# Will this change to a Trainium2 kernel pass its check?

The kernel runs 4 model parts in a row (moonenc, mixerb, ret350, qwenmoe) on the 8 cores of one Trainium2 chip. It is written with Tile and Bass and kept as a source tree under src/, which a build step joins into one file. The check builds it, runs it in the instruction-level simulator with the race detector on, and compares the outputs with a reference. The source before the change passes.

## The change

~~~diff
--- a/src/common/fold.py
+++ b/src/common/fold.py
@@ -5,8 +5,9 @@
         g = gain[:, c : c + 1]
         if c < again:
             other = chunks + c
-            nc.scalar.activation(work, raw[:, other, :], ACT.Copy, scale=gain[:, other : other + 1])
-            nc.vector.scalar_tensor_tensor(w[:, c, :], raw[:, c, :], g, work, op0=ALU.mult, op1=ALU.add)
+            part = work[c % len(work)]
+            nc.scalar.activation(part, raw[:, other, :], ACT.Copy, scale=gain[:, other : other + 1])
+            nc.vector.scalar_tensor_tensor(w[:, c, :], raw[:, c, :], g, part, op0=ALU.mult, op1=ALU.add)
         else:
             nc.vector.tensor_scalar(w[:, c, :], raw[:, c, :], g, None, op0=ALU.mult)
         yield
--- a/src/common/rank0.py
+++ b/src/common/rank0.py
@@ -1,6 +1,32 @@
+from concourse.libnrt import ArmIdentity
+from concourse.replica_groups import get_dma_mask_from_physical
+from src.common.base import CORES, ENGINE
 from src.common.tokens import block_rows, every_row
+NODE = 128
+HOME = {ArmIdentity(i, n=NODE).logical: ArmIdentity(i, n=NODE).pa for i in range(NODE)}
+def route(arm):
+    rank = arm.logical % CORES
+    home = HOME[arm.logical - rank]
+    return rank, home, get_dma_mask_from_physical(arm.pa.phys, home.phys)
+def send(k, slots, mine, every):
+    cc, arrived = k.exchange.cc, k.exchange.free.pop(0)
+    masks = [route(ArmIdentity(i, n=NODE))[2] for i in range(NODE) if ArmIdentity(i, n=NODE).logical in range(1, CORES)]
+    total = sum(m.bit_count() for m in masks)
+    for arm in k.tc.SwitchCoreId([ENGINE.Pool], n=NODE):
+        rank, home, mask = route(arm)
+        if rank:
+            cc.remote_dma(slots[rank], mine, remote_sem=arrived, pid=home.pnc, routing_id=home.rid, dma_engine_mask=mask)
+        else:
+            cc.wait_inc(arrived, total, acquire=[every])
+def on_rank0(k, engines, emit):
+    for arm in k.tc.SwitchCoreId(engines, n=NODE):
+        if arm.logical % CORES == 0:
+            emit()
 def store_rows(k, out, every, mine, first_token, blocks):
-    k.exchange.gather(every, mine, "R p f -> S p R f")
-    for m in range(blocks):
-        k.nc.sync.dma_start(out=every_row(out, m, first_token).rearrange("r a n -> a r n"), in_=every[block_rows(m)])
+    def emit():
+        for m in range(blocks):
+            rows = every_row(out, m, first_token)
+            k.nc.sync.dma_start(out=rows[1:], in_=every[1:, block_rows(m)])
+            k.nc.sync.dma_start(out=rows[0], in_=mine[block_rows(m)])
+    on_rank0(k, [ENGINE.SP], emit)
 
--- a/src/common/stream.py
+++ b/src/common/stream.py
@@ -1,7 +1,7 @@
 from dataclasses import dataclass
 from concourse import mybir
 RING = 6
-DESCRIPTOR = 1024
+DESCRIPTOR = 256
 DMA_INC = 16
 @dataclass(frozen=True)
 class Load:
@@ -9,6 +9,10 @@
     index: tuple
     src: object
     cut: bool = False
+def columns(buf, src, first=slice(None)):
+    n = src.shape[2]
+    parts = [(slice(None), first, slice(a, min(a + DESCRIPTOR, n))) for a in range(0, n, DESCRIPTOR)]
+    return [Load(buf, part, src[part]) for part in parts]
 @dataclass(frozen=True)
 class Group:
     stage: str
--- a/src/mixerb/plan.py
+++ b/src/mixerb/plan.py
@@ -1,11 +1,11 @@
 from src.common.arena import Buf
 from src.common.base import BF16, F32
 from src.common.norms import SCRATCH
-from src.common.stream import Group, Load
+from src.common.stream import Group, Load, columns
 from src.common.tokens import BLOCKS, ROWS, every_row
 from src.mixerb.config import C_HID, CC, HC, KC, PER_CORE, T_HID, TC, TOKENS, WIDTH
 STAGES = ["mx.norm", "mx.tok", "mx.chan"]
-SMALL, UP, DOWN = "m0.out", "m0.out", ("m1.attn", "m1.out")
+SMALL, UP, DOWN = "m0.out", ("m1.attn", "m1.out"), ("m1.out", "mx.chan")
 def bufs():
     return [
         Buf("mx.x", (ROWS, WIDTH), F32, "mx.norm", "mx.chan"),
@@ -19,7 +19,7 @@
         Buf("mx.btu", (1, T_HID), BF16, SMALL, "mx.tok"),
         Buf("mx.wtd", (128, TC, TOKENS), BF16, SMALL, "mx.norm"),
         Buf("mx.wtdp", (128, TC, 8, ROWS), BF16, "m1.qkv", "mx.tok"),
-        Buf("mx.btd16", (ROWS, 1), BF16, "setup", "m1.qkv"),
+        Buf("mx.btd16", (ROWS, 1), BF16, "m1.qkv", "m1.qkv"),
         Buf("mx.btd", (ROWS, 1), F32, "m1.qkv", "mx.chan"),
         Buf("mx.thidT", (128, TC, PER_CORE), BF16, "mx.tok", "mx.tok"),
         Buf("mx.tm", (ROWS, 8, PER_CORE), BF16, "mx.tok", "mx.chan"),
@@ -29,7 +29,7 @@
         Buf("mx.hn", (ROWS, WIDTH), BF16, "mx.chan", "mx.chan"),
         Buf("mx.hT", (128, KC, ROWS), BF16, "mx.chan", "mx.chan"),
         Buf("mx.xT", (128, CC, ROWS), F32, "mx.chan", "mx.chan"),
-        Buf("mx.wup", (128, KC, C_HID), BF16, UP, "mx.chan"),
+        Buf("mx.wup", (128, KC, C_HID), BF16, UP[0], "mx.chan"),
         Buf("mx.wdown", (128, HC, WIDTH), BF16, DOWN[0], "mx.chan"),
         Buf("mx.wide", (128, 2, 512 // ROWS, ROWS), F32, "mx.chan", "mx.chan"),
         Buf("mx.hidT", (128, HC, ROWS), BF16, "mx.chan", "mx.chan"),
@@ -39,8 +39,8 @@
     whole = (slice(None),)
     cols = lambda v: v.rearrange("(p c) -> p c", c=KC)
     up, down = g("w_c0up").rearrange("(p c) n -> p c n", c=KC), g("w_c0down").rearrange("(c p) n -> p c n", p=128)
-    half = lambda i: (slice(None), slice(None), slice(C_HID // 2 * i, C_HID // 2 * (i + 1)))
-    some = lambda i: (slice(None), slice(HC // 2 * i, HC // 2 * (i + 1)))
+    half = lambda n, i: slice(n // 2 * i, n // 2 * (i + 1))
+    ups = [Load("mx.wup", (slice(None), half(KC, i)), up[:, half(KC, i)], True) for i in range(2)]
     small = [
         Load("mx.gt", whole, g("g_t0").partition_broadcast(ROWS)),
         Load("mx.bt", whole, g("b_t0").partition_broadcast(ROWS)),
@@ -52,7 +52,7 @@
         Group(SMALL, [Load("mx.wtd", whole, g("w_td0").rearrange("(c p) n -> p c n", p=128))]),
         Group(SMALL, small),
         Group(SMALL, [Load("mx.wtu", (slice(None), m), every_row(g("w_tu0"), m)) for m in range(BLOCKS)]),
-        Group(UP, [Load("mx.wup", half(i), up[half(i)]) for i in range(2)]),
-        *(Group(DOWN[i], [Load("mx.wdown", some(i), down[some(i)])]) for i in range(2)),
+        *(Group(UP[i], [ups[i]]) for i in range(2)),
+        *(Group(DOWN[i], columns("mx.wdown", down, half(HC, i))) for i in range(2)),
     ]
 
--- a/src/mixerb/start.py
+++ b/src/mixerb/start.py
@@ -1,7 +1,7 @@
 from src.common.base import CORES
 from src.common.tokens import PLACES, block_rows, own_rows
-def load_rows(k, pid):
-    for rows, part in own_rows(k.ins["mixerb_b_td0"].unsqueeze(1), pid):
+def load_rows(k):
+    for rows, part in own_rows(k.ins["mixerb_b_td0"].unsqueeze(1), k.nc.scalar.partition_id()):
         k.nc.scalar.dma_start(out=k.buf("mx.btd16")[rows], in_=part)
 def reorder(k):
     nc = k.nc
--- a/src/moonenc/plan.py
+++ b/src/moonenc/plan.py
@@ -17,11 +17,12 @@
     ]
     for i in range(LAYERS):
         p, meet = f"m{i}.", ("setup", "m0.attn")[i]
-        start, late = ("setup", "m0.attn")[i], ("setup", "m0.out")[i]
+        up = ("setup", "m0.out")[i]
+        start, late = ("setup", "m0.attn")[i], ("m0.attn", "m0.out")[i]
         out += [
             Buf(p + "wqkv", (KP, 3, KC, WIDTH), BF16, start, p + "qkv"),
             Buf(p + "wo", (KP, KC, WIDTH), BF16, start, p + "out"),
-            Buf(p + "wup", (KP + 1, KC, HIDDEN), BF16, start, p + "mlp"),
+            Buf(p + "wup", (KP + 1, KC, HIDDEN), BF16, up, p + "mlp"),
             Buf(p + "wdown", (128, HC, WIDTH), BF16, late, p + "mlp"),
             Buf(p + "bdown", (1, WIDTH), BF16, late, p + "mlp"),
             Buf(p + "ga", (KP, KC), BF16, start, p + "qkv"),
@@ -53,13 +54,13 @@
     tables = [Load("m." + n, (slice(None), m), every_row(ins["moonenc_" + n], m)) for n in ("cos", "sin") for m in range(BLOCKS)]
     out = []
     for i in range(LAYERS):
-        p, s, late = f"m{i}.", ("setup", "m0.attn")[i], ("setup", "m0.out")[i]
+        p, s, late = f"m{i}.", ("setup", "m0.attn")[i], ("m0.attn", "m0.out")[i]
         qkv = [Load(p + "wqkv", (slice(None), j), rows(g(n, i)), True) for j, n in ((1, "w_k"), (2, "w_v"), (0, "w_q"))]
         out += [
             Group(s, [Load(p + "ga", whole, gain(g("g_a", i)))] + qkv),
             *([Group(s, tables)] if i == 0 else []),
             Group(s, [Load(p + "wo", whole, rows(g("w_o", i)), True), Load(p + "gm", whole, gain(g("g_m", i)))]),
-            Group(s, [Load(p + "wup", (slice(0, KP),), rows(g("w_up", i)), True), Load(p + "wup", (slice(KP, KP + 1), KC - 1), g("b_up", i).unsqueeze(0))]),
+            Group(("setup", "m0.out")[i], [Load(p + "wup", (slice(0, KP),), rows(g("w_up", i)), True), Load(p + "wup", (slice(KP, KP + 1), KC - 1), g("b_up", i).unsqueeze(0))]),
             Group(late, [Load(p + "wdown", whole, g("w_down", i).rearrange("(c p) n -> p c n", p=128)), Load(p + "bdown", whole, g("b_down", i).unsqueeze(0))]),
         ]
     return out
--- a/src/moonenc/start.py
+++ b/src/moonenc/start.py
@@ -1,9 +1,13 @@
 from src.common.rope import pair_tables
 from src.common.tokens import own_rows
 from src.moonenc.config import HEAD, KP, LAYERS, VPAD
-def load_rows(k, pid):
-    for rows, part in own_rows(k.ins["moonenc_x"], pid):
-        k.nc.scalar.dma_start(out=k.buf("m.x16")[rows], in_=part)
+def load_rows(k):
+    nc = k.nc
+    queues = [(nc.scalar, nc.scalar.partition_id()), (nc.sync, nc.sync.partition_id())]
+    loads = [list(own_rows(k.ins["moonenc_x"], pid)) for _, pid in queues]
+    for m in range(len(loads[0])):
+        rows, part = loads[m % 2][m]
+        queues[m % 2][0].dma_start(out=k.buf("m.x16")[rows], in_=part)
 def pads(k):
     for i in range(LAYERS):
         p = f"m{i}."
--- a/src/qwenmoe/norm.py
+++ b/src/qwenmoe/norm.py
@@ -9,8 +9,8 @@
     rms_columns(k, r[:], sq[:], 0, 6, EPS)
     pairs = lambda v: v.rearrange("p c (h a) -> p c h a", h=2)
     spread = r[:].rearrange("p (h a) -> p h a", h=2).unsqueeze(1).to_broadcast([128, KC, 2, 16])
-    nc.vector.tensor_tensor(mine[:].rearrange("p (a h) c -> p c h a", h=2), pairs(x), spread, op=ALU.mult)
-    k.exchange.gather(k.buf("qw.hT")[:].rearrange("p (r t) c -> p r (t c)", t=ROWS), mine[:].rearrange("p t c -> p (t c)"), "R p f -> S p R f")
+    nc.vector.tensor_tensor(mine[:].rearrange("p c (a h) -> p c h a", h=2), pairs(x), spread, op=ALU.mult)
+    k.exchange.gather(k.buf("qw.hT")[:].rearrange("p r c t -> p r (c t)"), mine[:].rearrange("p c t -> p (c t)"), "R p f -> S p R f")
     k.warm(12, 7)
 def residual(k):
     nc, x2 = k.nc, k.buf("qw.x2")
--- a/src/qwenmoe/out_proj.py
+++ b/src/qwenmoe/out_proj.py
@@ -1,4 +1,5 @@
-from src.common.base import ALU, CORES, F32
+from src.common import rank0
+from src.common.base import ALU, CORES, ENGINE, F32
 from src.common.matmul import accumulate
 from src.common.tokens import BLOCK
 from src.qwenmoe.config import BLOCKS, COLS, OC
@@ -9,8 +10,14 @@
         pairs = [(mix[:, c // 2, c % 2, u::BLOCKS], k.buf("qw.wo")[:, c, :]) for c in range(OC)]
         accumulate(nc, ps[:], pairs)
         nc.vector.tensor_tensor(y[:, u], k.buf("qw.xcols")[:, u], ps[:], op=ALU.add)
-    k.exchange.gather(every[:].rearrange("p r u c -> p r (u c)"), y[:].rearrange("p u c -> p (u c)"), "R p f -> S p R f")
+    rank0.send(k, every[:].rearrange("p r f -> r p f"), y[:].rearrange("p u c -> p (u c)"), every[:])
+    own = every[:, 0, :].rearrange("p (u c) -> p u c", u=BLOCKS)
+    nc.gpsimd.tensor_copy(own, y[:])
+def store(k):
+    every = k.buf("qw.yall")[:].rearrange("p s (u c) -> u p s c", u=BLOCKS)
     out = k.outs[3].rearrange("(r a u) (s c) -> u (r a) s c", r=CORES, a=BLOCK, s=CORES)
-    for u in range(BLOCKS):
-        nc.sync.dma_start(out=out[u], in_=every[:, :, u, :])
+    def emit():
+        for u, queue in enumerate((k.nc.sync, k.nc.scalar)):
+            queue.dma_start(out=out[u], in_=every[u])
+    rank0.on_rank0(k, [ENGINE.SP, ENGINE.Activation], emit)
 
--- a/src/qwenmoe/plan.py
+++ b/src/qwenmoe/plan.py
@@ -5,7 +5,7 @@
 STAGES = ["qw.norm", "qw.qkv", "qw.attn", "qw.out"]
 SHARD = ("core_a", "core_b", "hbm")
 SHARDS = {f"qwenmoe_w_{n}": (None, SHARD) for n in "qkvo"} | {f"qwenmoe_b_{n}": (SHARD,) for n in "qkv"}
-LOAD, FOLD, OUT = "mx.chan", "rt.mlp", "rt.mlp"
+LOAD, FOLD, OUT = "rt.qkvg", "rt.mlp", "rt.out"
 def bufs():
     return [
         Buf("qw.raw", (128, 2 * KC, 3 * COLS), BF16, LOAD, FOLD),
@@ -13,13 +13,14 @@
         Buf("qw.w", (128, KC, 3 * COLS), BF16, FOLD, "qw.qkv"),
         Buf("qw.b", (1, 3 * COLS), BF16, LOAD, "qw.qkv"),
         Buf("qw.wo", (128, OC, COLS), BF16, OUT, "qw.out"),
-        Buf("qw.tables", (128, 2, 2, 64), BF16, LOAD, "rt.norm"),
-        Buf("qw.turns", (128, 2, TOKENS), BF16, "rt.norm", "qw.qkv"),
+        Buf("qw.tables", (128, 2, 2, 64), BF16, LOAD, "rt.out"),
+        Buf("qw.turns", (128, 2, TOKENS), BF16, "rt.out", "qw.qkv"),
         Buf("qw.mask", (128, 128), BF16, "rt.norm", "qw.attn"),
         Buf("qw.sq", (128, KC, ROWS), BF16, "qw.norm", "qw.norm"),
         Buf("qw.r", (128, ROWS), F32, "qw.norm", "qw.norm"),
-        Buf("qw.hTm", (128, ROWS, KC), BF16, "qw.norm", "qw.qkv"),
-        Buf("qw.hT", (128, CORES * ROWS, KC), BF16, "rt.core", "qw.qkv"),
+        Buf("qw.hTm", (128, KC, ROWS), BF16, "qw.norm", "qw.qkv"),
+        Buf("qw.hT", (128, CORES, KC, ROWS), BF16, "rt.core", "qw.qkv"),
+        Buf("qw.hV", (128, KC, TOKENS), BF16, "qw.qkv", "qw.qkv"),
         Buf("qw.x2", (ROWS, WIDTH), BF16, "qw.qkv", "qw.attn"),
         Buf("qw.xcols", (128, BLOCKS, COLS), BF16, "rt.core", "qw.out"),
         Buf("qw.work", (128, 4, TOKENS), F32, "qw.qkv", "qw.qkv"),
@@ -33,7 +34,7 @@
         Buf("qw.mixT", (128, HEADS, TOKENS), BF16, "qw.attn", "qw.out"),
         Buf("qw.mixall", (128, CORES, HEADS, TOKENS), BF16, "rt.core", "qw.out"),
         Buf("qw.y", (128, BLOCKS, COLS), BF16, "qw.out", "qw.out"),
-        Buf("qw.yall", (128, CORES, BLOCKS, COLS), BF16, "rt.core", "end"),
+        Buf("qw.yall", (128, CORES, BLOCKS * COLS), BF16, "rt.core", "end"),
     ]
 def groups(ins):
     g = lambda name: ins["qwenmoe_" + name]
--- a/src/qwenmoe/qkv.py
+++ b/src/qwenmoe/qkv.py
@@ -1,4 +1,4 @@
-from src.common.base import F32
+from src.common.base import CORES, F32
 from src.common.matmul import accumulate
 from src.common.rope import turn
 from src.qwenmoe.config import COLS, HEAD, HEADS, KC, TOKENS
@@ -10,14 +10,16 @@
         for s in range(2):
             for h in range(HEADS):
                 cols = slice(COLS * j + HEAD * h + 64 * s, COLS * j + HEAD * h + 64 * (s + 1))
-                done = accumulate(nc, ps[64 * h : 64 * (h + 1), s, :], [(b[:, cols], ones[0:1, 0:TOKENS])] + [(w[:, c, cols], hT[:, :, c]) for c in range(KC)])
+                done = accumulate(nc, ps[64 * h : 64 * (h + 1), s, :], [(b[:, cols], ones[0:1, 0:TOKENS])] + [(w[:, c, cols], hT[:, :, c, :]) for c in range(KC)])
                 if (j, s, h) == (1, 0, 0):
                     k.stream.gate(done[1])
         out, work = k.buf(f"qw.{n}T"), k.buf("qw.work")
         turn(nc, (out[:, 0], out[:, 1]), (ps[:, 0], ps[:, 1]), cos, sin, [work[:, i] for i in range(4)])
+    hV = k.buf("qw.hV")
+    nc.scalar.copy(hV[:].rearrange("p c (r t) -> p r c t", r=CORES), hT[:])
     ps, cols = k.bank(2, (128, 2, COLS), F32), slice(2 * COLS, 3 * COLS)
     for i in range(2):
-        pairs = [(hT[:, 128 * i : 128 * (i + 1), c], w[:, c, cols]) for c in range(KC)]
+        pairs = [(hV[:, c, 128 * i : 128 * (i + 1)], w[:, c, cols]) for c in range(KC)]
         accumulate(nc, ps[:, i, :], [(ones[0:1, 0:128], b[:, cols])] + pairs)
     nc.scalar.copy(k.buf("qw.v")[:], ps[:])
 
--- a/src/ret350/mlp.py
+++ b/src/ret350/mlp.py
@@ -3,7 +3,7 @@
 from src.common.kernel import GELU, LOG_EXP
 from src.common.norms import rms_columns
 from src.ret350.config import EPS, KC, ROWS
-def emit(k):
+def up(k):
     nc = k.nc
     xT, sq, xg, r, hT, hidT, w = (k.buf("rt." + n) for n in ("xT", "sq2", "xg", "r", "hT2", "hidT", "wup"))
     shape = [128, KC, ROWS]
@@ -16,7 +16,8 @@
     nc.vector.tensor_tensor(hT[:], xg[:], r[:].unsqueeze(1).to_broadcast(shape), op=ALU.mult)
     mlp.up(k, hidT[:], lambda m: [(w[:, c, 128 * m : 128 * (m + 1)], hT[:, c, :]) for c in range(KC)])
     k.table(LOG_EXP)
-    ps = k.bank(4, shape, F32)
-    mlp.down(k, ps, hidT[:], k.buf("rt.wdown"))
-    nc.vector.tensor_tensor(k.buf("y2T")[:], xT[:], ps[:], op=ALU.add)
+def down(k):
+    ps = k.bank(4, [128, KC, ROWS], F32)
+    mlp.down(k, ps, k.buf("rt.hidT")[:], k.buf("rt.wdown"))
+    k.nc.vector.tensor_tensor(k.buf("y2T")[:], k.buf("rt.xT")[:], ps[:], op=ALU.add)
 
--- a/src/ret350/plan.py
+++ b/src/ret350/plan.py
@@ -1,7 +1,7 @@
 from src.common.arena import Buf
 from src.common.base import BF16, CORES, F32, I32
 from src.common.norms import SCRATCH
-from src.common.stream import Group, Load
+from src.common.stream import Group, Load, columns
 from src.ret350.config import BLOCKS, DK, HALF, HC, HEADS, HIDDEN, KC, OC, QKVG, ROWS, TOKENS, WIDTH, YC
 STAGES = ["rt.norm", "rt.qkvg", "rt.core", "rt.out", "rt.mlp"]
 HEAD_SHARD, HALF_SHARD = ("core_a", "core_b"), ("core_a", "core_b", "hbm")
@@ -12,7 +12,7 @@
     "ret350_w_g": (None, HALF_SHARD),
     "ret350_log_decay": (HEAD_SHARD,),
 }
-SMALL, QKV, OUT, UP, DOWN = "m0.out", "m1.out", "mx.chan", "rt.qkvg", "rt.out"
+SMALL, QKV, OUT, UP, DOWN = "m0.out", "mx.chan", "mx.chan", "rt.qkvg", "rt.qkvg"
 def bufs():
     return [
         Buf("rt.tables", (128, 2, 4, 128), BF16, SMALL, "m1.qkv"),
@@ -21,9 +21,9 @@
         Buf("rt.decay", (128, 1), F32, "m1.qkv", "m1.qkv"),
         Buf("rt.gap", (128, TOKENS), I32, "m1.qkv", "m1.qkv"),
         Buf("rt.fade", (128, 2, TOKENS), F32, "m1.qkv", "rt.core"),
-        Buf("rt.raw", (128, KC, QKVG), BF16, QKV, "mx.chan"),
-        Buf("rt.fold", (128, QKVG), F32, "mx.chan", "mx.chan"),
-        Buf("rt.w", (128, YC, QKVG), BF16, "mx.chan", "rt.qkvg"),
+        Buf("rt.raw", (128, KC, QKVG), BF16, QKV, "rt.norm"),
+        Buf("rt.fold", (128, QKVG), F32, "rt.norm", "rt.norm"),
+        Buf("rt.w", (128, YC, QKVG), BF16, "rt.norm", "rt.qkvg"),
         Buf("rt.sq", (128, YC, ROWS), BF16, "rt.norm", "rt.norm"),
         Buf("rt.r", (128, ROWS), F32, "rt.norm", "rt.mlp"),
         Buf("rt.hTm", (128, 16, YC, BLOCKS), BF16, "rt.norm", "rt.qkvg"),
@@ -57,12 +57,11 @@
     cols = lambda a, n: (slice(None), slice(None), slice(a, a + n))
     tables = [Load("rt.tables", (slice(None), i), rows(g(n))) for i, n in enumerate(("cos", "sin"))]
     shards = [("w_q", 0, DK), ("w_k", DK, DK), ("w_v", 2 * DK, HALF), ("w_g", 2 * DK + HALF, HALF)]
-    half = lambda i: cols(HIDDEN // 2 * i, HIDDEN // 2)
     return [
         Group(SMALL, [Load("rt.decay16", whole, g("log_decay").partition_broadcast(128))] + tables),
         *(Group(QKV, [Load("rt.raw", cols(a, n), rows(g(name)))]) for name, a, n in shards),
-        Group(OUT, [Load("rt.wo", whole, rows(g("w_o")))]),
-        Group(UP, [Load("rt.wup", half(i), rows(g("w_up"))[half(i)]) for i in range(2)]),
-        Group(DOWN, [Load("rt.wdown", whole, rows(g("w_down")))]),
+        Group(OUT, columns("rt.wo", rows(g("w_o")))),
+        Group(UP, columns("rt.wup", rows(g("w_up")))),
+        Group(DOWN, columns("rt.wdown", rows(g("w_down")))),
     ]
 
--- a/src/schedule.py
+++ b/src/schedule.py
@@ -13,38 +13,39 @@
 ORDERED = {ENGINE.PE, ENGINE.Activation, ENGINE.DVE, ENGINE.Pool, ENGINE.SP}
 def all_bufs():
     hand = [
-        Buf("y0", (80, 416), BF16, "mx.norm", "mx.tok"),
+        Buf("y0", (80, 416), BF16, "mx.norm", "mx.chan"),
         Buf("y1T", (128, 6, 80), BF16, "mx.chan", "rt.out"),
-        Buf("y1", (80, 768), BF16, "rt.qkvg", "rt.core"),
+        Buf("y1", (80, 768), BF16, "rt.qkvg", "rt.out"),
         Buf("y2T", (128, 8, 64), BF16, "rt.mlp", "qw.qkv"),
-        Buf("y2", (64, 1024), BF16, "qw.qkv", "qw.attn"),
+        Buf("y2", (64, 1024), BF16, "qw.qkv", "qw.out"),
     ]
     shared = consts.bufs("setup", "end") + vectors.bufs("m0.out", "qw.qkv") + hand
     return shared + moon_plan.bufs() + mixer_plan.bufs() + ret_plan.bufs() + qwen_plan.bufs()
 def steps(k, ins, outs):
     nc = k.nc
-    every = [nc.dram_tensor(f"y{i}all", [rows, CORES, n], BF16)[:, :, :] for i, (rows, n) in enumerate(((80, 416), (80, 768), (64, 1024)))]
+    every = [nc.dram_tensor(f"y{i}all", [CORES, rows, n], BF16)[:, :, :] for i, (rows, n) in enumerate(((80, 416), (80, 768), (64, 1024)))]
     meet = lambda *names, also=(): k.exchange.meet([*(k.buf(n)[:] for n in names), *also], len(names) + len(also))
+    send = lambda i: rank0.send(k, every[i], k.buf(f"y{i}")[:], every[i])
     store = lambda i, first, blocks: rank0.store_rows(k, outs[i], every[i], k.buf(f"y{i}")[:], first, blocks)
     def setup():
         k.table(LOG_EXP)
-        pid = nc.scalar.partition_id()
-        moon_start.load_rows(k, pid)
-        mixer_start.load_rows(k, pid)
+        moon_start.load_rows(k)
         consts.make(k)
         meet("m0.all", "m0.mix")
         moon_start.pads(k)
     def late_setup():
+        mixer_start.load_rows(k)
         consts.make_late(k)
         vectors.make(k, 5)
         ret_start.tables(k)
         ret_start.fade(k)
         mixer_start.reorder(k)
     def ret_fold():
-        for _ in fold(k, k.buf("rt.w"), k.buf("rt.raw"), vectors.columns(k, "ret350_g_a"), 6, 2, k.buf("rt.fold")[:]):
+        for _ in fold(k, k.buf("rt.w"), k.buf("rt.raw"), vectors.columns(k, "ret350_g_a"), 6, 2, [k.buf("rt.fold")[:]]):
             pass
     def qwen_fold():
-        for c, _ in enumerate(fold(k, k.buf("qw.w"), k.buf("qw.raw"), vectors.columns(k, "qwenmoe_g_a"), 8, 8, k.buf("qw.fold")[:, 0])):
+        work = [k.buf("qw.fold")[:, i] for i in range(2)]
+        for _ in fold(k, k.buf("qw.w"), k.buf("qw.raw"), vectors.columns(k, "qwenmoe_g_a"), 8, 8, work):
             pass
     out = {"setup": [setup]}
     for i in range(2):
@@ -55,17 +56,17 @@
     out["m1.qkv"] += [late_setup]
     out["m1.attn"] += [lambda: meet("mx.hch", "mx.tmall", also=[every[0]])]
     out["mx.norm"] = [lambda: norm.emit(k)]
-    out["mx.tok"] = [lambda: token_mix.emit(k), lambda: store(0, 0, 5), lambda: meet("rt.hT", "rt.sgall", "rt.mixall", also=[every[1]])]
-    out["mx.chan"] = [lambda: channel_norm.emit(k), ret_fold, lambda: channel_mlp.emit(k)]
-    out["rt.norm"] = [lambda: ret_norm.emit(k), lambda: qwen_start.tables(k), lambda: qwen_start.mask(k)]
+    out["mx.tok"] = [lambda: token_mix.emit(k), lambda: send(0), lambda: meet("rt.hT", "rt.sgall", "rt.mixall", also=[every[1]])]
+    out["mx.chan"] = [lambda: channel_norm.emit(k), lambda: channel_mlp.emit(k), lambda: store(0, 0, 5)]
+    out["rt.norm"] = [lambda: ret_norm.emit(k), ret_fold]
     out["rt.qkvg"] = [lambda: qkvg.emit(k), lambda: hand_over.tokens_first(k, k.buf("y1")[:], k.buf("y1T")[:], 6, nc.scalar.copy)]
-    out["rt.core"] = [lambda: retention.emit(k), lambda: store(1, 0, 5), lambda: meet("qw.hT", "qw.xcols", "qw.mixall", "qw.yall", also=[every[2]])]
-    out["rt.out"] = [lambda: gate.emit(k), lambda: ret_out.emit(k)]
-    out["rt.mlp"] = [lambda: ret_mlp.emit(k), qwen_fold]
+    out["rt.core"] = [lambda: retention.emit(k), lambda: send(1), lambda: meet("qw.hT", "qw.xcols", "qw.mixall", "qw.yall", also=[every[2]])]
+    out["rt.out"] = [lambda: gate.emit(k), lambda: ret_out.emit(k), lambda: store(1, 0, 5), lambda: qwen_start.tables(k), lambda: qwen_start.mask(k)]
+    out["rt.mlp"] = [lambda: ret_mlp.up(k), qwen_fold, lambda: ret_mlp.down(k)]
     out["qw.norm"] = [lambda: qwen_norm.emit(k)]
     out["qw.qkv"] = [lambda: hand_over.tokens_first(k, k.buf("y2")[:], k.buf("y2T")[:], 3, nc.scalar.copy), lambda: qwen_qkv.emit(k), lambda: qwen_norm.residual(k)]
-    out["qw.attn"] = [lambda: qwen_attention.emit(k), lambda: store(2, 128, 4)]
-    out["qw.out"] = [lambda: qwen_out.emit(k)]
+    out["qw.attn"] = [lambda: qwen_attention.emit(k), lambda: send(2)]
+    out["qw.out"] = [lambda: qwen_out.emit(k), lambda: store(2, 128, 4), lambda: qwen_out.store(k)]
     return out
 def run(tc, stack, ins, outs):
     arena = Arena(tc, stack, all_bufs(), STAGES)
~~~

## Review

The diff makes rank0.send take a semaphore with k.exchange.free.pop(0) and call cc.remote_dma and cc.wait_inc itself. Where are the exchange's free list, meet and gather defined, and which lines of src/ use remote_dma, wait_inc, acquire or SwitchCoreId before the change?

~~~text
$ grep -rnE 'free\b|remote_dma|wait_inc|SwitchCoreId|def (meet|gather)|exchange\.|class Exchange|alloc_semaphore' src
src/qwenmoe/norm.py:13:    k.exchange.gather(k.buf("qw.hT")[:].rearrange("p (r t) c -> p r (t c)", t=ROWS), mine[:].rearrange("p t c -> p (t c)"), "R p f -> S p R f")
src/qwenmoe/norm.py:19:    k.exchange.scatter(k.buf("qw.xcols")[:], x2[:], "R (u a) (S c) -> S (R a) u c", a=BLOCK)
src/qwenmoe/attention.py:37:    k.exchange.gather(k.buf("qw.mixall")[:].rearrange("p r h t -> p r (h t)"), flat("qw.mixT"), "R p f -> S p R f")
src/qwenmoe/out_proj.py:12:    k.exchange.gather(every[:].rearrange("p r u c -> p r (u c)"), y[:].rearrange("p u c -> p (u c)"), "R p f -> S p R f")
src/mixerb/norm.py:15:    k.exchange.scatter(k.buf("mx.hch")[:], h16[:], "R (m a) (S c) -> S (R a) m c", a=BLOCK)
src/mixerb/token_mix.py:23:    k.exchange.scatter(k.buf("mx.tmall")[:], tm[:], "R p S c -> S p R c")
src/schedule.py:27:    meet = lambda *names, also=(): k.exchange.meet([*(k.buf(n)[:] for n in names), *also], len(names) + len(also))
src/schedule.py:82:    k.exchange.leave()
src/ret350/norm.py:15:    k.exchange.gather(k.buf("rt.hT")[:].rearrange(flat, a=16), mine[:].rearrange("p a c u -> p (a c u)"), "R p f -> S p R f")
src/ret350/retention.py:25:    k.exchange.scatter(k.buf("rt.mixall")[:], mix[:], "R (S a) u c -> S (u a) R c")
src/ret350/qkvg.py:25:    k.exchange.scatter(k.buf("rt.sgall")[:], sg[:], "R (S a) u c -> S (u a) R c")
src/common/rank0.py:3:    k.exchange.gather(every, mine, "R p f -> S p R f")
src/common/stream.py:20:        self.ring = [tc.alloc_semaphore(f"stream{i}") for i in range(RING)]
src/common/exchange.py:2:class Exchange:
src/common/exchange.py:5:    def meet(self, outs, sems):
src/common/exchange.py:9:        self.free = list(self.cc.sems)
src/common/exchange.py:15:        arrived = self.free.pop(0)
src/common/exchange.py:16:        inc = self.cc.remote_dma_broadcast_einops(out, src, remote_sem=arrived, sizes=sizes, **pattern)
src/common/exchange.py:17:        self.cc.wait_inc(arrived, inc, acquire=[out])
src/common/exchange.py:18:    def gather(self, out, src, pattern, **sizes):
src/moonenc/attention.py:56:    k.exchange.scatter(k.buf(p + "mix")[:], mine[:], "R (S a) m e -> S (m a) R e", a=BLOCK)
src/moonenc/qkv.py:14:    k.exchange.scatter(k.buf(p + "all")[:].rearrange("p m j e -> p m (j e)"), qkv[:].rearrange("t h j e -> t (h j e)"), "R (m a) (S f) -> S (R a) m f", a=BLOCK)
~~~

The grep puts the Exchange class in src/common/exchange.py with meet, free and the wait_inc at line 17, and the stream's ring in src/common/stream.py line 20; remote_dma alone and SwitchCoreId are not in the old source. How do the ring's counts and gates work, given that the diff changes DESCRIPTOR and splits the groups into many loads?

~~~text
$ cat -n src/common/stream.py | sed -n '1,80p'
1	from dataclasses import dataclass
2	from concourse import mybir
3	RING = 6
4	DESCRIPTOR = 1024
5	DMA_INC = 16
6	@dataclass(frozen=True)
7	class Load:
8	    buf: str
9	    index: tuple
10	    src: object
11	    cut: bool = False
12	@dataclass(frozen=True)
13	class Group:
14	    stage: str
15	    loads: list
16	class Stream:
17	    def __init__(self, tc, arena, groups):
18	        self.tc, self.nc, self.arena = tc, tc.nc, arena
19	        self.groups = list(groups)
20	        self.ring = [tc.alloc_semaphore(f"stream{i}") for i in range(RING)]
21	        self.turn, self.held_by = 0, None
22	    def gate(self, ins):
23	        self.held_by = ins
24	    def pump(self, stage):
25	        for g in self.groups:
26	            if g.stage == stage:
27	                self.start(g.loads)
28	    def start(self, loads):
29	        sem = self.ring[self.turn % RING]
30	        self.turn += 1
31	        names = list(dict.fromkeys(x.buf for x in loads))
32	        with self.tc.tile_critical(name="load_" + names[0].replace(".", "_"), done={(sem, DMA_INC * len(loads)): [self.arena.get(n)[:] for n in names]}) as section:
33	            for x in loads:
34	                cut = dict(max_dma_last_dim=DESCRIPTOR) if x.cut else {}
35	                self.nc.sync.dma_start(out=self.arena.get(x.buf)[x.index], in_=x.src, **cut).then_inc(sem, DMA_INC)
36	        if self.held_by is not None:
37	            info = mybir.DependencyInfo(mybir.DependencyClass.Sync, mybir.DependencyReason.DATA)
38	            self.tc.add_manual_dep(section, self.held_by.ins.name, info, reason="weights wait for the exchange")
39	            self.held_by = None
~~~

The first grep named src/schedule.py lines 27 and 82 as users of the exchange, and the diff edits stages and buffer spans there. What does the run function at the end of that file do with the arena, the stages and the engine order, and which stage does each step start in?

~~~text
$ cat -n src/schedule.py | sed -n '1,80p'
1	from src.common import consts, hand_over, rank0, vectors
2	from src.common.arena import Arena, Buf
3	from src.common.base import BF16, CORES, ENGINE
4	from src.common.fold import fold
5	from src.common.kernel import LOG_EXP, Kernel
6	from src.common.stream import Group, Stream
7	from src.mixerb import channel_mlp, channel_norm, norm, plan as mixer_plan, start as mixer_start, token_mix
8	from src.moonenc import attention, mlp, out_proj, plan as moon_plan, qkv, start as moon_start
9	from src.qwenmoe import attention as qwen_attention, norm as qwen_norm, out_proj as qwen_out, plan as qwen_plan, qkv as qwen_qkv, start as qwen_start
10	from src.ret350 import gate, mlp as ret_mlp, norm as ret_norm, out_proj as ret_out, plan as ret_plan, qkvg, retention, start as ret_start
11	STAGES = ["setup", *moon_plan.STAGES, *mixer_plan.STAGES, *ret_plan.STAGES, *qwen_plan.STAGES, "end"]
12	SHARDS = ret_plan.SHARDS | qwen_plan.SHARDS
13	ORDERED = {ENGINE.PE, ENGINE.Activation, ENGINE.DVE, ENGINE.Pool, ENGINE.SP}
14	def all_bufs():
15	    hand = [
16	        Buf("y0", (80, 416), BF16, "mx.norm", "mx.tok"),
17	        Buf("y1T", (128, 6, 80), BF16, "mx.chan", "rt.out"),
18	        Buf("y1", (80, 768), BF16, "rt.qkvg", "rt.core"),
19	        Buf("y2T", (128, 8, 64), BF16, "rt.mlp", "qw.qkv"),
20	        Buf("y2", (64, 1024), BF16, "qw.qkv", "qw.attn"),
21	    ]
22	    shared = consts.bufs("setup", "end") + vectors.bufs("m0.out", "qw.qkv") + hand
23	    return shared + moon_plan.bufs() + mixer_plan.bufs() + ret_plan.bufs() + qwen_plan.bufs()
24	def steps(k, ins, outs):
25	    nc = k.nc
26	    every = [nc.dram_tensor(f"y{i}all", [rows, CORES, n], BF16)[:, :, :] for i, (rows, n) in enumerate(((80, 416), (80, 768), (64, 1024)))]
27	    meet = lambda *names, also=(): k.exchange.meet([*(k.buf(n)[:] for n in names), *also], len(names) + len(also))
28	    store = lambda i, first, blocks: rank0.store_rows(k, outs[i], every[i], k.buf(f"y{i}")[:], first, blocks)
29	    def setup():
30	        k.table(LOG_EXP)
31	        pid = nc.scalar.partition_id()
32	        moon_start.load_rows(k, pid)
33	        mixer_start.load_rows(k, pid)
34	        consts.make(k)
35	        meet("m0.all", "m0.mix")
36	        moon_start.pads(k)
37	    def late_setup():
38	        consts.make_late(k)
39	        vectors.make(k, 5)
40	        ret_start.tables(k)
41	        ret_start.fade(k)
42	        mixer_start.reorder(k)
43	    def ret_fold():
44	        for _ in fold(k, k.buf("rt.w"), k.buf("rt.raw"), vectors.columns(k, "ret350_g_a"), 6, 2, k.buf("rt.fold")[:]):
45	            pass
46	    def qwen_fold():
47	        for c, _ in enumerate(fold(k, k.buf("qw.w"), k.buf("qw.raw"), vectors.columns(k, "qwenmoe_g_a"), 8, 8, k.buf("qw.fold")[:, 0])):
48	            pass
49	    out = {"setup": [setup]}
50	    for i in range(2):
51	        for s, f in (("qkv", qkv.emit), ("attn", attention.emit), ("out", out_proj.emit), ("mlp", mlp.emit)):
52	            out[f"m{i}.{s}"] = [lambda f=f, i=i: f(k, i)]
53	    out["m0.qkv"] += [lambda: moon_start.tables(k)]
54	    out["m0.attn"] += [lambda: meet("m1.all", "m1.mix")]
55	    out["m1.qkv"] += [late_setup]
56	    out["m1.attn"] += [lambda: meet("mx.hch", "mx.tmall", also=[every[0]])]
57	    out["mx.norm"] = [lambda: norm.emit(k)]
58	    out["mx.tok"] = [lambda: token_mix.emit(k), lambda: store(0, 0, 5), lambda: meet("rt.hT", "rt.sgall", "rt.mixall", also=[every[1]])]
59	    out["mx.chan"] = [lambda: channel_norm.emit(k), ret_fold, lambda: channel_mlp.emit(k)]
60	    out["rt.norm"] = [lambda: ret_norm.emit(k), lambda: qwen_start.tables(k), lambda: qwen_start.mask(k)]
61	    out["rt.qkvg"] = [lambda: qkvg.emit(k), lambda: hand_over.tokens_first(k, k.buf("y1")[:], k.buf("y1T")[:], 6, nc.scalar.copy)]
62	    out["rt.core"] = [lambda: retention.emit(k), lambda: store(1, 0, 5), lambda: meet("qw.hT", "qw.xcols", "qw.mixall", "qw.yall", also=[every[2]])]
63	    out["rt.out"] = [lambda: gate.emit(k), lambda: ret_out.emit(k)]
64	    out["rt.mlp"] = [lambda: ret_mlp.emit(k), qwen_fold]
65	    out["qw.norm"] = [lambda: qwen_norm.emit(k)]
66	    out["qw.qkv"] = [lambda: hand_over.tokens_first(k, k.buf("y2")[:], k.buf("y2T")[:], 3, nc.scalar.copy), lambda: qwen_qkv.emit(k), lambda: qwen_norm.residual(k)]
67	    out["qw.attn"] = [lambda: qwen_attention.emit(k), lambda: store(2, 128, 4)]
68	    out["qw.out"] = [lambda: qwen_out.emit(k)]
69	    return out
70	def run(tc, stack, ins, outs):
71	    arena = Arena(tc, stack, all_bufs(), STAGES)
72	    groups = moon_plan.groups(ins) + [Group("m0.out", vectors.loads(ins))] + mixer_plan.groups(ins) + ret_plan.groups(ins) + qwen_plan.groups(ins)
73	    k = Kernel(tc, ins, outs, arena, Stream(tc, arena, groups))
74	    todo = steps(k, ins, outs)
75	    stack.enter_context(tc.manual_schedule(engines=ORDERED))
76	    for stage in STAGES:
77	        arena.enter(stage)
78	        with tc.nc.named_scope(stage):
79	            for step in todo.get(stage, ()):
80	                step()
~~~

The stream file shows that pump starts a group when its stage matches and that a load's wait count is 16 per Load; line 76 begins the stage loop, but line 81 was not shown. Exchange.meet was not in those lines and stays open. Where in the loop does pump stand against the steps of the stage, now that the diff gives the second mx.wdown group the stage mx.chan?

~~~text
$ cat -n src/schedule.py | sed -n '76,90p'
76	    for stage in STAGES:
77	        arena.enter(stage)
78	        with tc.nc.named_scope(stage):
79	            for step in todo.get(stage, ()):
80	                step()
81	            k.stream.pump(stage)
82	    k.exchange.leave()
~~~

Line 81 pumps a stage's groups after the steps of that stage have been emitted, so the second mx.wdown half, now grouped at mx.chan, is issued after channel_mlp.emit in line 59's stage. Does channel_mlp.emit read the whole of mx.wdown, or does it start that stage's groups itself before its second matmul?

~~~text
$ cat -n src/mixerb/channel_mlp.py | sed -n '1,40p'
1	from src.common import mlp, vectors
2	from src.common.base import ALU, F32
3	from src.common.kernel import LOG_EXP
4	from src.common.tokens import ROWS
5	from src.mixerb.config import CC, HC, KC
6	def emit(k):
7	    nc = k.nc
8	    hT, up, down, hidT = k.buf("mx.hT"), k.buf("mx.wup"), k.buf("mx.wdown"), k.buf("mx.hidT")
9	    pairs = lambda m: [(up[:, c, 128 * m : 128 * (m + 1)], hT[:, c, :]) for c in range(KC)]
10	    mlp.up(k, hidT[:], pairs, vectors.columns(k, "mixerb_b_c0up"), k.buf("mx.wide"))
11	    k.table(LOG_EXP)
12	    ps = k.bank(4, (128, CC, ROWS), F32)
13	    mlp.down(k, ps, hidT[:], down)
14	    nc.vector.tensor_tensor(k.buf("y1T")[:], ps[:], k.buf("mx.xT")[:], op=ALU.add)
~~~

Lines 8 and 13 hand the whole mx.wdown tile to mlp.down, and emit holds no pump, so the answer now rests on mlp.down in src/common/mlp.py, which line 1 imports. Does mlp.down read every chunk of the weight, or does either mlp function start loads or yield to a pump?

~~~text
$ cat -n src/common/mlp.py | sed -n '1,60p'
1	from src.common.base import ACT, ALU, F32
2	from src.common.matmul import accumulate
3	BANKS = (0, 1, 2, 3)
4	def up(k, hidT, pairs, bias=None, wide=None):
5	    nc, (_, chunks, rows) = k.nc, hidT.shape
6	    per_bank = 512 // rows
7	    for g, a in enumerate(range(0, chunks, per_bank)):
8	        part = slice(a, min(a + per_bank, chunks))
9	        n = part.stop - a
10	        ps = k.bank(BANKS[g % len(BANKS)], (128, n, rows), F32)
11	        for m in range(a, part.stop):
12	            accumulate(nc, ps[:, m - a, :], pairs(m))
13	        src = ps[:]
14	        if bias is not None:
15	            src = wide[:, g % 2, 0:n, :]
16	            nc.vector.tensor_tensor(src, ps[:], bias[:, part].unsqueeze(2).to_broadcast([128, n, rows]), op=ALU.add)
17	        nc.scalar.activation(hidT[:, part, :], src, ACT.Gelu_apprx_tanh)
18	def down(k, ps, hidT, w):
19	    for c in range(ps.shape[1]):
20	        accumulate(k.nc, ps[:, c, :], [(w[:, m, 128 * c : 128 * (c + 1)], hidT[:, m, :]) for m in range(hidT.shape[1])])
~~~

The diff's second mx.wdown group is pumped at mx.chan, after that stage's steps by src/schedule.py line 81. Do pump, start or the stream get called from anywhere else in src/, which lines touch mx.wdown, and where are HC and C_HID defined, so that the late half is known?

~~~text
$ grep -rnE 'pump\(|\.start\(|stream\.|wdown|\bHC\b.*=|C_HID =' src
src/qwenmoe/qkv.py:15:                    k.stream.gate(done[1])
src/mixerb/config.py:4:C_HID, HC = 3072, 24
src/mixerb/channel_mlp.py:8:    hT, up, down, hidT = k.buf("mx.hT"), k.buf("mx.wup"), k.buf("mx.wdown"), k.buf("mx.hidT")
src/mixerb/plan.py:33:        Buf("mx.wdown", (128, HC, WIDTH), BF16, DOWN[0], "mx.chan"),
src/mixerb/plan.py:56:        *(Group(DOWN[i], [Load("mx.wdown", some(i), down[some(i)])]) for i in range(2)),
src/mixerb/channel_norm.py:12:    k.stream.gate(first)
src/schedule.py:81:            k.stream.pump(stage)
src/ret350/config.py:7:HIDDEN, HC = 2048, 16
src/ret350/mlp.py:20:    mlp.down(k, ps, hidT[:], k.buf("rt.wdown"))
src/ret350/gate.py:11:            k.stream.gate(first)
src/ret350/plan.py:51:        Buf("rt.wdown", (128, HC, WIDTH), BF16, DOWN, "rt.mlp"),
src/ret350/plan.py:66:        Group(DOWN, [Load("rt.wdown", whole, rows(g("w_down")))]),
src/ret350/qkvg.py:14:                k.stream.gate(done[0])
src/common/stream.py:24:    def pump(self, stage):
src/common/stream.py:27:                self.start(g.loads)
src/moonenc/config.py:5:HC = 13
src/moonenc/mlp.py:13:    hT, up, down, hidT, x = k.buf(p + "hT"), k.buf(p + "wup"), k.buf(p + "wdown"), k.buf(p + "hidT"), k.buf("m.x")
src/moonenc/mlp.py:18:    accumulate(nc, y[:], [(hidT[:, m, :], down[:, m, :]) for m in range(HC)], first=False)
src/moonenc/plan.py:25:            Buf(p + "wdown", (128, HC, WIDTH), BF16, late, p + "mlp"),
src/moonenc/plan.py:63:            Group(late, [Load(p + "wdown", whole, g("w_down", i).rearrange("(c p) n -> p c n", p=128)), Load(p + "bdown", whole, g("b_down", i).unsqueeze(0))]),
src/moonenc/attention.py:16:        k.stream.gate(first)
src/moonenc/out_proj.py:9:    k.stream.gate(strided(nc, ps, k.buf(p + "mix")[:].rearrange("t h e -> t (h e)"), k.buf("ident"), KC))
~~~

Line 71 of src/schedule.py builds the Arena over all buffers and line 77 enters each stage. How does src/common/arena.py, named by the import in line 2, place buffers and release them, so that a read issued ahead of its load finds either unwritten bytes or another buffer's bytes?

~~~text
$ cat -n src/common/arena.py | sed -n '1,75p'
1	from dataclasses import dataclass
2	from src.common.base import PSUM, nbytes
3	SBUF_BYTES = 205 * 1024
4	BANK_BYTES = 2048
5	BANKS = 8
6	ALIGN = 64
7	@dataclass(frozen=True)
8	class Buf:
9	    name: str
10	    shape: tuple
11	    dtype: object
12	    first: str
13	    last: str
14	    @property
15	    def size(self):
16	        n = nbytes(self.dtype)
17	        for d in self.shape[1:]:
18	            n *= d
19	        return -(-n // ALIGN) * ALIGN
20	def solve(bufs, stages):
21	    at = {s: i for i, s in enumerate(stages)}
22	    placed, offsets = [], {}
23	    for b in sorted(bufs, key=lambda b: (-b.size, at[b.first])):
24	        assert b.name not in offsets and at[b.first] <= at[b.last], b
25	        taken = sorted((o, o + p.size) for o, p in placed if at[p.first] <= at[b.last] and at[b.first] <= at[p.last])
26	        offset = 0
27	        for low, high in taken:
28	            if offset + b.size <= low:
29	                break
30	            offset = max(offset, high)
31	        placed.append((offset, b))
32	        offsets[b.name] = offset
33	    return offsets, max(o + p.size for o, p in placed)
34	class Arena:
35	    def __init__(self, tc, stack, bufs, stages):
36	        self.bufs = {b.name: b for b in bufs}
37	        self.stages = stages
38	        self.offsets, self.used = solve(bufs, stages)
39	        assert self.used <= SBUF_BYTES, f"the plan needs {self.used} of {SBUF_BYTES} bytes"
40	        self.sbuf = stack.enter_context(tc.tile_pool(name="arena", bufs=1))
41	        self.psum = stack.enter_context(tc.tile_pool(name="banks", bufs=1, space=PSUM))
42	        self.stage = stages[0]
43	        self.live, self.count = {}, 0
44	    def enter(self, stage):
45	        self.stage = stage
46	    def get(self, name):
47	        b, at = self.bufs[name], self.stages.index
48	        assert at(b.first) <= at(self.stage) <= at(b.last), f"{name} used in {self.stage}, planned {b.first}..{b.last}"
49	        if name not in self.live:
50	            tag = name.replace(".", "_")
51	            self.live[name] = self.sbuf.tile(list(b.shape), b.dtype, name=tag, tag=tag, offset=self.offsets[name])
52	        return self.live[name]
53	    def bank(self, first, shape, dtype):
54	        self.count += 1
55	        tag = f"bank{first}_{self.count}"
56	        return self.psum.tile(list(shape), dtype, name=tag, tag=tag, offset=first * BANK_BYTES)
~~~

mlp.down reads every chunk m of hidT, HC is 24, src/schedule.py line 81 is the single pump call, and arena tiles carry offsets without a fill. What do the libraries do at build or in the simulator when an instruction reads a tile part that no earlier instruction wrote?

~~~text
$ grep -rnE '[Uu]ninitiali[sz]ed|[Uu]nwritten|never written|not (yet )?(been )?written|before (it is|being|it was) written|read before|read_before' lib/concourse
(library or docs, not printed)
~~~

The mx.chan finding stands on src/schedule.py lines 79-81; the exchange remains open, and the first grep put meet, the semaphore list and wait_inc in src/common/exchange.py lines 2-18. What do meet and leave there do, given a send in which rank 0 alone waits?

~~~text
$ cat -n src/common/exchange.py | sed -n '1,40p'
1	from src.common.base import ALL_CORES
2	class Exchange:
3	    def __init__(self, tc):
4	        self.tc, self.block = tc, None
5	    def meet(self, outs, sems):
6	        self.leave()
7	        self.block = self.tc.collective(replica_groups=ALL_CORES, shared_outs=list(outs), sems=sems)
8	        self.cc = self.block.__enter__()
9	        self.free = list(self.cc.sems)
10	    def leave(self):
11	        if self.block is not None:
12	            self.block.__exit__(None, None, None)
13	            self.block = None
14	    def _send(self, out, src, sizes, **pattern):
15	        arrived = self.free.pop(0)
16	        inc = self.cc.remote_dma_broadcast_einops(out, src, remote_sem=arrived, sizes=sizes, **pattern)
17	        self.cc.wait_inc(arrived, inc, acquire=[out])
18	    def gather(self, out, src, pattern, **sizes):
19	        self._send(out, src, sizes, repeat=pattern)
20	    def scatter(self, out, src, pattern, **sizes):
21	        self._send(out, src, sizes, rearrange=pattern)
~~~

The arena lines show that get asserts the stage span and that a too large plan is refused at line 39. The diff indexes qw.fold with 0 and 1 and moves qw.raw, qw.wo and the tables. Do the shapes and spans in src/qwenmoe/plan.py, a file of the diff, allow these uses at build time?

~~~text
$ cat -n src/qwenmoe/plan.py | sed -n '1,60p'
1	from src.common.arena import Buf
2	from src.common.base import BF16, CORES, F32
3	from src.common.stream import Group, Load
4	from src.qwenmoe.config import BLOCKS, COLS, HEADS, KC, OC, ROWS, TOKENS, WIDTH, Y
5	STAGES = ["qw.norm", "qw.qkv", "qw.attn", "qw.out"]
6	SHARD = ("core_a", "core_b", "hbm")
7	SHARDS = {f"qwenmoe_w_{n}": (None, SHARD) for n in "qkvo"} | {f"qwenmoe_b_{n}": (SHARD,) for n in "qkv"}
8	LOAD, FOLD, OUT = "mx.chan", "rt.mlp", "rt.mlp"
9	def bufs():
10	    return [
11	        Buf("qw.raw", (128, 2 * KC, 3 * COLS), BF16, LOAD, FOLD),
12	        Buf("qw.fold", (128, 2, 3 * COLS), F32, FOLD, FOLD),
13	        Buf("qw.w", (128, KC, 3 * COLS), BF16, FOLD, "qw.qkv"),
14	        Buf("qw.b", (1, 3 * COLS), BF16, LOAD, "qw.qkv"),
15	        Buf("qw.wo", (128, OC, COLS), BF16, OUT, "qw.out"),
16	        Buf("qw.tables", (128, 2, 2, 64), BF16, LOAD, "rt.norm"),
17	        Buf("qw.turns", (128, 2, TOKENS), BF16, "rt.norm", "qw.qkv"),
18	        Buf("qw.mask", (128, 128), BF16, "rt.norm", "qw.attn"),
19	        Buf("qw.sq", (128, KC, ROWS), BF16, "qw.norm", "qw.norm"),
20	        Buf("qw.r", (128, ROWS), F32, "qw.norm", "qw.norm"),
21	        Buf("qw.hTm", (128, ROWS, KC), BF16, "qw.norm", "qw.qkv"),
22	        Buf("qw.hT", (128, CORES * ROWS, KC), BF16, "rt.core", "qw.qkv"),
23	        Buf("qw.x2", (ROWS, WIDTH), BF16, "qw.qkv", "qw.attn"),
24	        Buf("qw.xcols", (128, BLOCKS, COLS), BF16, "rt.core", "qw.out"),
25	        Buf("qw.work", (128, 4, TOKENS), F32, "qw.qkv", "qw.qkv"),
26	        Buf("qw.qT", (128, 2, TOKENS), BF16, "qw.qkv", "qw.attn"),
27	        Buf("qw.kT", (128, 2, TOKENS), BF16, "qw.qkv", "qw.attn"),
28	        Buf("qw.v", (128, 2, COLS), BF16, "qw.qkv", "qw.attn"),
29	        Buf("qw.max", (128, 8), F32, "qw.attn", "qw.attn"),
30	        Buf("qw.sum", (128, 8), F32, "qw.attn", "qw.attn"),
31	        Buf("qw.p", (128, HEADS, 2, TOKENS), BF16, "qw.attn", "qw.attn"),
32	        Buf("qw.pT", (128, HEADS, 3, 128), BF16, "qw.attn", "qw.attn"),
33	        Buf("qw.mixT", (128, HEADS, TOKENS), BF16, "qw.attn", "qw.out"),
34	        Buf("qw.mixall", (128, CORES, HEADS, TOKENS), BF16, "rt.core", "qw.out"),
35	        Buf("qw.y", (128, BLOCKS, COLS), BF16, "qw.out", "qw.out"),
36	        Buf("qw.yall", (128, CORES, BLOCKS, COLS), BF16, "rt.core", "end"),
37	    ]
38	def groups(ins):
39	    g = lambda name: ins["qwenmoe_" + name]
40	    whole = (slice(None),)
41	    rows = lambda w: w.rearrange("(c p) n -> p c n", p=128)
42	    cols = lambda j: (slice(None), slice(None), slice(COLS * j, COLS * (j + 1)))
43	    small = [Load("qw.b", (slice(None), slice(COLS * j, COLS * (j + 1))), g("b_" + n).unsqueeze(0)) for j, n in enumerate("qkv")]
44	    small += [Load("qw.tables", (slice(None), i), rows(g(n))) for i, n in enumerate(("cos", "sin"))]
45	    return [
46	        Group(LOAD, small),
47	        *(Group(LOAD, [Load("qw.raw", cols(j), rows(g("w_" + n)))]) for j, n in enumerate("qkv")),
48	        Group(OUT, [Load("qw.wo", whole, rows(g("w_o")))]),
49	    ]
~~~

The lib grep pointed to bass_interp_rust.pyi lines 462-465, where the simulator's check for reads of unwritten or foreign bytes is on by default, and qw.fold at plan line 12 has two slots. Exchange lines 5-17 show that meet leaves the earlier collective before it opens the next, but not whether one rank may wait alone. Do the names imported by rank0.send exist in the library with these arguments?

~~~text
$ grep -rnE 'def (remote_dma|wait_inc|SwitchCoreId|get_dma_mask_from_physical|collective)\b|class ArmIdentity|class SwitchCoreId|SwitchCoreId =|routing_id: |dma_engine_mask: int' lib/concourse
(library or docs, not printed)
~~~

The last grep showed that ArmIdentity, get_dma_mask_from_physical, remote_dma, wait_inc and SwitchCoreId exist in the library, but it did not show whether one rank may wait alone, so the send stays open. The load of the second half of mx.wdown is decided by printed lines. Which outcome does the check give for the changed kernel?

## Verdict

1. The diff moves the second mx.wdown group, chunks 12 to 23 of HC = 24 (mixerb/config.py line 4), from stage m1.out to mx.chan.
2. Before, src/schedule.py lines 79-81 issued both halves after the steps of m1.attn and m1.out, stages ahead of the reader.
3. Now line 81 pumps the mx.chan group after lines 79-80 have emitted that stage's steps, channel_mlp.emit among them. Line 81 is the only pump call in src/, by the grep.
4. channel_mlp.py line 13 calls mlp.down, whose lines 19-20 read w[:, m] for every chunk of hidT. Its second half has no earlier write. The later DMA can be ordered only behind these reads, so no wait supplies the weights. Arena.get, lines 46-52, permits both uses and fills nothing.
5. The simulator's uninitialized-read check is on by default and raises for unwritten or foreign bytes, by bass_interp_rust.pyi lines 462-465. This weighs most and should fire.
6. qw.fold indices 0 and 1 fit its two slots (qwenmoe/plan.py line 12); its span is FOLD.
7. Open: the rank-0 send and count (exchange.py lines 5-17 show only the old wait), the arena total against 205 KiB (arena.py line 39), and the split of cut loads at DESCRIPTOR 256. A build failure from these would come first, but no printed line shows one; each is weighed as less likely.

Forecast: bad read.

## The check

~~~text
tile_stack_moonenc_mixerb_ret350_qwenmoe.py: 49 modules, 1254 lines
E   concourse.bass_interp.WorkerFailure: Worker process crashed during simulation: 1 (exit code 1), 2 (exit code 1), 3 (exit code 1), 4 (exit code 1), 5 (exit code 1), 6 (exit code 1), 7 (exit code 1), 8 (exit code 1)
E   Worker 1 raised RuntimeError: Attempt to read data for sbuf tensor mx_wdown_853 (id: 86) accessed memory that's potentially conflicting with
E     - m1_qmT_690 (debug: Some(OpDebugInfo(OpDebugInfoData { op_name: None, tensorizer_id: None, filename: Some("tile_stack_moonenc_mixerb_ret350_qwenmoe.py"), lineno: Some(65), bass_funcname: Some("common_arena__Arena.get"), kernel_name: Some("test_tile_stack_moonenc_mixerb_ret350_qwenmoe:timed_kernel/m1.attn"), 
E    [len(self.mem_ids) = 158]
E   caused by RuntimeError: in instruction I-4585: OpDebugInfo(OpDebugInfoData { op_name: None, tensorizer_id: None, filename: Some("tile_stack_moonenc_mixerb_ret350_qwenmoe.py"), lineno: Some(297), bass_funcname: Some("common_matmul__accumulate"), kernel_name: Some("test_tile_stack_moonenc_mixerb_ret350_qwenmoe:timed_kernel/mx.chan"), 
E   (The other workers' errors are in this exception's `raised`, and on stderr.)
1 failed
~~~

## Finding the cause

The run confirmed the bad read: a matmul in scope mx.chan found bytes of m1_qmT under mx_wdown. What do the stage lists of the moonenc and mixerb plans give as stages between m1.out and mx.chan, and which calls set a gate that the next group would take?

~~~text
$ grep -rnE '^STAGES|STAGES =|DOWN|\bgate\(|held_by' src
src/qwenmoe/plan.py:5:STAGES = ["qw.norm", "qw.qkv", "qw.attn", "qw.out"]
src/qwenmoe/qkv.py:15:                    k.stream.gate(done[1])
src/mixerb/plan.py:7:STAGES = ["mx.norm", "mx.tok", "mx.chan"]
src/mixerb/plan.py:8:SMALL, UP, DOWN = "m0.out", ("m1.attn", "m1.out"), ("m1.out", "mx.chan")
src/mixerb/plan.py:33:        Buf("mx.wdown", (128, HC, WIDTH), BF16, DOWN[0], "mx.chan"),
src/mixerb/plan.py:56:        *(Group(DOWN[i], columns("mx.wdown", down, half(HC, i))) for i in range(2)),
src/mixerb/channel_norm.py:12:    k.stream.gate(first)
src/schedule.py:11:STAGES = ["setup", *moon_plan.STAGES, *mixer_plan.STAGES, *ret_plan.STAGES, *qwen_plan.STAGES, "end"]
src/ret350/gate.py:11:            k.stream.gate(first)
src/ret350/plan.py:6:STAGES = ["rt.norm", "rt.qkvg", "rt.core", "rt.out", "rt.mlp"]
src/ret350/plan.py:15:SMALL, QKV, OUT, UP, DOWN = "m0.out", "mx.chan", "mx.chan", "rt.qkvg", "rt.qkvg"
src/ret350/plan.py:51:        Buf("rt.wdown", (128, HC, WIDTH), BF16, DOWN, "rt.mlp"),
src/ret350/plan.py:65:        Group(DOWN, columns("rt.wdown", rows(g("w_down")))),
src/ret350/qkvg.py:14:                k.stream.gate(done[0])
src/common/stream.py:25:        self.turn, self.held_by = 0, None
src/common/stream.py:26:    def gate(self, ins):
src/common/stream.py:27:        self.held_by = ins
src/common/stream.py:40:        if self.held_by is not None:
src/common/stream.py:42:            self.tc.add_manual_dep(section, self.held_by.ins.name, info, reason="weights wait for the exchange")
src/common/stream.py:43:            self.held_by = None
src/moonenc/plan.py:8:STAGES = [f"m{i}.{s}" for i in range(LAYERS) for s in PARTS]
src/moonenc/attention.py:16:        k.stream.gate(first)
src/moonenc/out_proj.py:9:    k.stream.gate(strided(nc, ps, k.buf(p + "mix")[:].rearrange("t h e -> t (h e)"), k.buf("ident"), KC))
~~~

The bad read stands on the pump order in src/schedule.py lines 76-81. The first grep for the stream put a gate at src/mixerb/channel_norm.py line 12. Which instruction does that gate hold the next group on, since in the failed order that next group was the late half of mx.wdown?

~~~text
$ cat -n src/mixerb/channel_norm.py | sed -n '1,30p'
1	from src.common import vectors
2	from src.common.base import ALU, BF16, F32
3	from src.common.kernel import GELU
4	from src.common.norms import layer_norm
5	from src.common.tokens import ROWS
6	from src.common.transposes import gained, strided
7	from src.mixerb.config import CC, EPS, KC, STAT_PIECES
8	def emit(k):
9	    nc = k.nc
10	    x, hn, hT, xT = k.buf("mx.x"), k.buf("mx.hn"), k.buf("mx.hT"), k.buf("mx.xT")
11	    first = nc.vector.scalar_tensor_tensor(x[:], k.buf("mx.tmall")[:].rearrange("p r c -> p (r c)"), k.buf("mx.btd")[:], x[:], op0=ALU.add, op1=ALU.add)
12	    k.stream.gate(first)
13	    layer_norm(k, hn[:], x[:], k.buf("mx.scratch"), STAT_PIECES, EPS)
14	    k.table(GELU)
15	    px = k.bank(6, (128, CC, ROWS), F32)
16	    for c in range(CC):
17	        nc.tensor.transpose(px[:, c, :], x[:, 128 * c : 128 * (c + 1)], k.buf("ident32")[0:ROWS, 0:ROWS])
18	    ps = k.bank(7, (128, KC, ROWS), BF16)
19	    strided(nc, ps, hn, k.buf("ident"), KC)
20	    gained(nc, hT[:], ps[:], k.buf("mx.gc")[:], k.buf("mx.bc")[:])
21	    bias = vectors.columns(k, "mixerb_b_c0down")
22	    nc.vector.tensor_tensor(xT[:], px[:], bias.unsqueeze(2).to_broadcast([128, CC, ROWS]), op=ALU.add)
~~~

The early release of a half of mx.wdown must fall in a stage ahead of mx.chan. The diff puts a send into mx.tok after token_mix.emit. Which engines and waits does src/mixerb/token_mix.py set, so that loads pumped after that stage or after mx.norm are not held by something on the sync queue?

~~~text
$ cat -n src/mixerb/token_mix.py | sed -n '1,30p'
1	from src.common.base import ACT, F32
2	from src.common.kernel import LOG_EXP
3	from src.common.matmul import accumulate
4	from src.common.tokens import BLOCKS, ROWS
5	from src.mixerb.config import PER_CORE, TC
6	def emit(k):
7	    nc = k.nc
8	    h, up, ones = k.buf("mx.hch"), k.buf("mx.wtu"), k.buf("ones")
9	    hidT = k.buf("mx.thidT")
10	    ps = k.bank(0, (128, TC, PER_CORE), F32)
11	    for c in range(TC):
12	        cols = slice(128 * c, 128 * (c + 1))
13	        pairs = [(k.buf("mx.btu")[:, cols], ones[0:1, 0:PER_CORE])] + [(up[:, m, cols], h[:, m, :]) for m in range(BLOCKS)]
14	        accumulate(nc, ps[:, c, :], pairs)
15	    nc.scalar.activation(hidT[:], ps[:], ACT.Gelu_apprx_tanh)
16	    k.table(LOG_EXP)
17	    down, tm = k.buf("mx.wtdp"), k.buf("mx.tm")
18	    for g in range(2):
19	        ps = k.bank(1 + g, (ROWS, 4, PER_CORE), F32)
20	        for j in range(4):
21	            accumulate(nc, ps[:, j, :], [(down[:, c, 4 * g + j, :], hidT[:, c, :]) for c in range(TC)])
22	        (nc.vector.tensor_copy, nc.scalar.copy)[g](tm[:, 4 * g : 4 * g + 4, :], ps[:])
23	    k.exchange.scatter(k.buf("mx.tmall")[:], tm[:], "R p S c -> S p R c")
24	    k.warm(28, 3)
~~~

The changed plan file now holds the patched constants and groups. What are the exact lines for DOWN and for the two mx.wdown groups in src/mixerb/plan.py, and which buffers lie in the stages from m1.out to mx.chan?

~~~text
$ cat -n src/mixerb/plan.py | sed -n '1,60p'
1	from src.common.arena import Buf
2	from src.common.base import BF16, F32
3	from src.common.norms import SCRATCH
4	from src.common.stream import Group, Load, columns
5	from src.common.tokens import BLOCKS, ROWS, every_row
6	from src.mixerb.config import C_HID, CC, HC, KC, PER_CORE, T_HID, TC, TOKENS, WIDTH
7	STAGES = ["mx.norm", "mx.tok", "mx.chan"]
8	SMALL, UP, DOWN = "m0.out", ("m1.attn", "m1.out"), ("m1.out", "mx.chan")
9	def bufs():
10	    return [
11	        Buf("mx.x", (ROWS, WIDTH), F32, "mx.norm", "mx.chan"),
12	        Buf("mx.gt", (ROWS, WIDTH), BF16, SMALL, "mx.norm"),
13	        Buf("mx.bt", (ROWS, WIDTH), BF16, SMALL, "mx.norm"),
14	        Buf("mx.h", (ROWS, WIDTH), F32, "mx.norm", "mx.norm"),
15	        Buf("mx.h16", (ROWS, WIDTH), BF16, "mx.norm", "mx.tok"),
16	        Buf("mx.scratch", (ROWS, SCRATCH), F32, "mx.norm", "mx.chan"),
17	        Buf("mx.hch", (128, BLOCKS, PER_CORE), BF16, "m1.attn", "mx.tok"),
18	        Buf("mx.wtu", (128, BLOCKS, T_HID), BF16, SMALL, "mx.tok"),
19	        Buf("mx.btu", (1, T_HID), BF16, SMALL, "mx.tok"),
20	        Buf("mx.wtd", (128, TC, TOKENS), BF16, SMALL, "mx.norm"),
21	        Buf("mx.wtdp", (128, TC, 8, ROWS), BF16, "m1.qkv", "mx.tok"),
22	        Buf("mx.btd16", (ROWS, 1), BF16, "m1.qkv", "m1.qkv"),
23	        Buf("mx.btd", (ROWS, 1), F32, "m1.qkv", "mx.chan"),
24	        Buf("mx.thidT", (128, TC, PER_CORE), BF16, "mx.tok", "mx.tok"),
25	        Buf("mx.tm", (ROWS, 8, PER_CORE), BF16, "mx.tok", "mx.chan"),
26	        Buf("mx.tmall", (ROWS, 8, PER_CORE), BF16, "m1.attn", "mx.chan"),
27	        Buf("mx.gc", (128, KC), BF16, SMALL, "mx.chan"),
28	        Buf("mx.bc", (128, KC), BF16, SMALL, "mx.chan"),
29	        Buf("mx.hn", (ROWS, WIDTH), BF16, "mx.chan", "mx.chan"),
30	        Buf("mx.hT", (128, KC, ROWS), BF16, "mx.chan", "mx.chan"),
31	        Buf("mx.xT", (128, CC, ROWS), F32, "mx.chan", "mx.chan"),
32	        Buf("mx.wup", (128, KC, C_HID), BF16, UP[0], "mx.chan"),
33	        Buf("mx.wdown", (128, HC, WIDTH), BF16, DOWN[0], "mx.chan"),
34	        Buf("mx.wide", (128, 2, 512 // ROWS, ROWS), F32, "mx.chan", "mx.chan"),
35	        Buf("mx.hidT", (128, HC, ROWS), BF16, "mx.chan", "mx.chan"),
36	    ]
37	def groups(ins):
38	    g = lambda name: ins["mixerb_" + name]
39	    whole = (slice(None),)
40	    cols = lambda v: v.rearrange("(p c) -> p c", c=KC)
41	    up, down = g("w_c0up").rearrange("(p c) n -> p c n", c=KC), g("w_c0down").rearrange("(c p) n -> p c n", p=128)
42	    half = lambda n, i: slice(n // 2 * i, n // 2 * (i + 1))
43	    ups = [Load("mx.wup", (slice(None), half(KC, i)), up[:, half(KC, i)], True) for i in range(2)]
44	    small = [
45	        Load("mx.gt", whole, g("g_t0").partition_broadcast(ROWS)),
46	        Load("mx.bt", whole, g("b_t0").partition_broadcast(ROWS)),
47	        Load("mx.btu", whole, g("b_tu0").unsqueeze(0)),
48	        Load("mx.gc", whole, cols(g("g_c0"))),
49	        Load("mx.bc", whole, cols(g("b_c0"))),
50	    ]
51	    return [
52	        Group(SMALL, [Load("mx.wtd", whole, g("w_td0").rearrange("(c p) n -> p c n", p=128))]),
53	        Group(SMALL, small),
54	        Group(SMALL, [Load("mx.wtu", (slice(None), m), every_row(g("w_tu0"), m)) for m in range(BLOCKS)]),
55	        *(Group(UP[i], [ups[i]]) for i in range(2)),
56	        *(Group(DOWN[i], columns("mx.wdown", down, half(HC, i))) for i in range(2)),
57	    ]
~~~

The last reads gave the stages from m1.out to mx.chan as m1.mlp, likely, then mx.norm and mx.tok, and showed gates but no sync-engine line in token_mix.emit; the gate at channel_norm line 12 takes the next group. Line 8 of the mixer plan holds the fatal stage. Does the kernel pass once the second group is pumped at mx.norm?

The message names mx_wdown, read by common_matmul accumulate in scope mx.chan, with bytes that still belong to m1_qmT. The diff sets DOWN in src/mixerb/plan.py line 8 to ("m1.out", "mx.chan"), so line 56 places chunks 12 to 23 of HC = 24 in stage mx.chan. src/schedule.py lines 79-81 emit that stage's steps first and pump its groups after them. channel_mlp.emit line 13 therefore calls mlp.down, which reads every chunk, ahead of the load of the second half. The tile has a slot from m1.out, without a fill, and the DMA can be ordered only after the reads. The second half of line 8's DOWN pair set it off; the cut into columns did not.

~~~diff
--- a/src/mixerb/plan.py
+++ b/src/mixerb/plan.py
@@ -5,7 +5,7 @@
 from src.common.tokens import BLOCKS, ROWS, every_row
 from src.mixerb.config import C_HID, CC, HC, KC, PER_CORE, T_HID, TC, TOKENS, WIDTH
 STAGES = ["mx.norm", "mx.tok", "mx.chan"]
-SMALL, UP, DOWN = "m0.out", ("m1.attn", "m1.out"), ("m1.out", "mx.chan")
+SMALL, UP, DOWN = "m0.out", ("m1.attn", "m1.out"), ("m1.out", "mx.norm")
 def bufs():
     return [
         Buf("mx.x", (ROWS, WIDTH), F32, "mx.norm", "mx.chan"),
~~~

The second half of mx.wdown is issued after the steps of mx.norm, two stages ahead of its reader, and its DMA count is waited for by the matmuls. The bad read should be gone and the check likely passes; the rank-0 send remains the least examined part.

~~~text
tile_stack_moonenc_mixerb_ret350_qwenmoe.py: 49 modules, 1254 lines
Relative error of output 0 in the simulator: 4.239e-03
Relative error of output 1 in the simulator: 5.111e-03
Relative error of output 2 in the simulator: 7.573e-03
Relative error of output 3 in the simulator: 8.316e-03
1 passed
~~~

## Why

The change set DOWN in src/mixerb/plan.py to ("m1.out", "mx.chan"), which put the load of chunks 12 to 23 of mx.wdown in its reader's own stage. src/schedule.py lines 79-81 emit a stage's steps first and then pump its groups. In mx.chan, channel_mlp.emit thus called mlp.down, which reads all 24 chunks, ahead of that load. The changed kernel failed in accumulate in scope mx.chan: the read of mx_wdown conflicted with m1_qmT. With mx.norm in place of mx.chan as the single edit, the check passed, which isolates the stage name as the cause of this failure.

In these runs, the read of mx.wdown failed when its second half was pumped after its reader in mx.chan, and held when both halves were pumped in stages before mx.chan.

Read before the verdict: src/common/stream.py:1-80, src/schedule.py:1-80, src/schedule.py:76-90, src/mixerb/channel_mlp.py:1-40, src/common/mlp.py:1-60, src/common/arena.py:1-75, src/common/exchange.py:1-40, src/qwenmoe/plan.py:1-60.
